# Will this change to a Trainium2 kernel pass its check?

The kernel runs 3 model parts in a row (gemma, jetmoe, whisper) on the 8 cores of one Trainium2 chip. It is written with Tile and Bass and kept as a source tree under src/, which a build step joins into one file. The check builds it, runs it in the instruction-level simulator with the race detector on, and compares the outputs with a reference. The source before the change passes.

## The change

~~~diff
--- a/src/common/arena.py
+++ b/src/common/arena.py
@@ -1,23 +1,30 @@
+import random
 from concourse import bass
 from src.common.types import BF16, F32, P, size_of
 SBUF_BYTES = 207 * 1024
 BANK_BYTES = 2048
 BANKS = 8
-def lay_out(buffers, start, limit):
-    placed, at = [], {}
-    for name, size, first, last in sorted(buffers, key=lambda b: -b[1]):
-        assert name not in at and first <= last, name
+def place_in_order(buffers, start):
+    placed, at, top = [], {}, start
+    for name, size, first, last in buffers:
         size = -(-size // 32) * 32
-        taken = sorted((o, o + s) for o, s, f, l in placed if f <= last and first <= l)
         offset = start
-        for lo, hi in taken:
+        for lo, hi in sorted((o, o + s) for o, s, f, l in placed if f <= last and first <= l):
             if offset + size <= lo:
                 break
             offset = max(offset, hi)
-        assert offset + size <= limit, f"arena: no room for {name} ({size} bytes)"
         placed.append((offset, size, first, last))
-        at[name] = (offset, size)
-    return at
+        at[name], top = (offset, size), max(top, offset + size)
+    return at, top
+def lay_out(buffers, start, limit):
+    assert len({b[0] for b in buffers}) == len(buffers) and all(b[2] <= b[3] for b in buffers)
+    chance = random.Random(1)
+    for spread in range(400):
+        order = sorted(buffers, key=lambda b: -b[1] * (1 + chance.random() * spread / 100))
+        at, top = place_in_order(order, start)
+        if top <= limit:
+            return at
+    raise AssertionError(f"arena: the buffers do not fit ({top} > {limit})")
 class Arena:
     def __init__(self, tc, ctx, stages, buffers, ring_bytes):
         index = {s: i for i, s in enumerate(stages)}
--- a/src/common/reduce.py
+++ b/src/common/reduce.py
@@ -16,19 +16,19 @@
                 part = kit.arena.tile(f"{layer}_recv", [P, half_width(width, h)], BF16, part=2 * j + h, parts=2 * BLOCKS)
                 self.recv[j, h] = part
         self.acc = None
-    def open(self):
-        self.kit.exchange.open(list(self.recv.values()))
+    def open(self, *others):
+        self.kit.exchange.open([*self.recv.values(), *others], len(self.recv) + 2 * len(others))
     def send_tile(self, j, h):
         return self.kit.arena.tile(f"{self.layer}_send", [P, half_width(self.width, h)], BF16, part=(2 * j + h) % 3, parts=3)
     def send(self, j, h, rows):
         self.kit.exchange.scatter(self.recv[j, h][:], rows[:], "R (S p) f -> S (R p) f")
-    def fold(self, j, h, banks):
+    def fold(self, steps, banks, first=True, last=True):
         kit = self.kit
-        if self.acc is None:
+        if first:
             self.acc = [kit.arena.bank(b, [P, STEP], F32) for b in banks]
-        first, last = (j, h) == (0, 0), (j, h) == (BLOCKS - 1, 1)
-        for i, lo, n in parts_of(self.width, h):
-            lhsT, rhs = kit.consts.fold[:, h * BLOCKS + j, :], self.recv[j, h][:, lo : lo + n]
-            product = kit.nc.tensor.matmul(self.acc[i][:, :n], lhsT, rhs, start=first, stop=last)
-        return product
+        for k, (j, h) in enumerate(steps):
+            for i, lo, n in parts_of(self.width, h):
+                lhsT, rhs = kit.consts.fold[:, h * BLOCKS + j, :], self.recv[j, h][:, lo : lo + n]
+                kit.nc.tensor.matmul(self.acc[i][:, :n], lhsT, rhs, start=first and k == 0, stop=last and k == len(steps) - 1)
+        return self.acc
 
--- a/src/common/stream.py
+++ b/src/common/stream.py
@@ -1,20 +1,20 @@
 from src.common.order import behind
 from src.common.types import BF16, P
-RING_BYTES = 120 * 1024
+RING_BYTES = 104 * 1024
 class Load:
-    def __init__(self, name, source, chunks, cols, rows=P, parts=None):
-        self.name, self.chunks, self.cols = name, chunks, cols
+    def __init__(self, name, source, chunks, cols, rows=P, parts=None, home=None):
+        self.name, self.chunks, self.cols, self.home = name, chunks, cols, home
         self.parts = parts or [(lambda t: t[:rows], source)]
         self.bytes = chunks * cols * 2
 def blocked(name, w, first, chunks, cols=None, rows=P):
     lo, hi = cols or (0, w.shape[-1])
     source = w[first * rows : (first + chunks) * rows, lo:hi].rearrange("(c p) n -> p c n", p=rows)
     return Load(name, source, chunks, hi - lo, rows)
-def striped(name, w, first, chunks, cols=None, base=0, count=None):
+def striped(name, w, first, chunks, cols=None, base=0, count=None, home=None):
     lo, hi = cols or (0, w.shape[-1])
     count = count or w.shape[0] // P
     source = w[base : base + P * count, lo:hi].rearrange("(p c) n -> p c n", p=P)[:, first : first + chunks, :]
-    return Load(name, source, chunks, hi - lo)
+    return Load(name, source, chunks, hi - lo, home=home)
 class Stream:
     def __init__(self, tc, arena, loads):
         self.tc, self.nc, self.arena, self.loads = tc, tc.nc, arena, loads
@@ -23,19 +23,21 @@
         for i, w in enumerate(loads):
             if at + w.bytes > RING_BYTES:
                 at = 0
-            self.place.append((at, at + w.bytes))
-            at += -(-w.bytes // 32) * 32
+            size = 0 if w.home else -(-w.bytes // 32) * 32
+            self.place.append((at, at + size))
+            at += size
             self.needs.append(self._before(i))
         assert len({w.name for w in loads}) == len(loads)
         self.done, self.tiles, self.next = set(), {}, 0
         self.held, self.gate = False, None
     def _before(self, i):
         lo, hi = self.place[i]
-        return [j for j in range(i) if self.place[j][0] < hi and lo < self.place[j][1]]
+        return [j for j in range(i) if max(lo, self.place[j][0]) < min(hi, self.place[j][1])]
     def fill(self):
         while not self.held and self.next < len(self.loads) and all(self.loads[j].name in self.done for j in self.needs[self.next]):
             w = self.loads[self.next]
-            t = self.arena.raw(w.name, self.arena.ring_at + self.place[self.next][0], [P, w.chunks, w.cols], BF16)
+            shape, at = [P, w.chunks, w.cols], self.arena.ring_at + self.place[self.next][0]
+            t = self.arena.tile(w.home, shape, BF16) if w.home else self.arena.raw(w.name, at, shape, BF16)
             for where, source in w.parts:
                 load = self.nc.sync.dma_start(out=where(t), in_=source)
                 if self.gate is not None:
--- a/src/gemma/attention.py
+++ b/src/gemma/attention.py
@@ -19,17 +19,14 @@
             self.mix(i)
             if i < 2:
                 self.scores(i + 2)
-            kit.fill(2)
+            kit.fill((2, 1, 0, 0)[i])
             self.project(i)
         kit.stream.hold()
         kit.stream.free("g_o0", "g_o1")
         kit.keep(g_ga2=kit.vectors.ready("g_ga2", 1.0), g_gm=kit.vectors.ready("g_gm", 1.0))
         post.open_gather(kit)
-        kit.fill(2)
-        for j in range(4):
-            for h in range(2):
-                self.sums.fold(j, h, (0, 1, 3))
-        kit.keep(g_o=self.sums.acc)
+        kit.fill(1)
+        kit.keep(g_o=self.sums.fold([(j, h) for j in range(4) for h in range(2)], (0, 1, 3)))
     def keys_of(self, i):
         first = max(0, i - 2)
         return first, i - first + 1
--- a/src/gemma/finish.py
+++ b/src/gemma/finish.py
@@ -26,6 +26,7 @@
             nc.scalar.activation(out=junk[part, :n], in_=rows[part, i * STEP : i * STEP + n], func=AF.Square, accum_out=small[part, 8 + i : 9 + i])
     post.add_normed(kit, kit["g_d"], kit["g_gm2"], kit["g_x2"], rows, y, small, 4, squares)
     nc.vector.tensor_reduce(out=small[:, 5:6], in_=small[:, 8:11], axis=AX.X, op=ALU.add)
+    kit.fill(2)
     total = norms.pair_sum(nc, arena, kit.consts, 4, small[:, 5:6])
     norms.rstd(nc, kit.consts, small[:, 6:7], total[:], NEXT_D, NEXT_EPS)
     norms.split_float(nc, x3[:, 0:1], x3[:, 1:2], small[:, 6:7])
--- a/src/gemma/mlp.py
+++ b/src/gemma/mlp.py
@@ -40,12 +40,10 @@
             evac.copy(send[:, lo : lo + width], ps[:])
         sums.send(j, h, send)
         if (j, h) == (3, 0):
-            for k in range(4):
-                sums.fold(k // 2, k % 2, (5, 6, 7))
+            sums.fold([(k // 2, k % 2) for k in range(4)], (5, 6, 7), last=False)
     stream.hold()
     stream.free(*[f"g_down{i}" for i in range(3)])
     finish.open_gather(kit)
-    for k in range(4, 8):
-        sums.fold(k // 2, k % 2, (5, 6, 7))
-    kit.keep(g_d=sums.acc)
+    kit.fill()
+    kit.keep(g_d=sums.fold([(k // 2, k % 2) for k in range(4, 8)], (5, 6, 7), first=False))
 
--- a/src/gemma/post.py
+++ b/src/gemma/post.py
@@ -33,7 +33,7 @@
     total = norms.pair_sum(nc, arena, kit.consts, 2, small[:, 5:6])
     norms.rstd(nc, kit.consts, small[:, 6:7], total[:], D, EPS)
     kit.keep(g_x2=x2)
-    kit.fill(2)
+    kit.fill(1)
     gather_turned(kit, h, x2, small[:, 6:7])
 def gather_turned(kit, h, x2, scale):
     nc, arena, gain = kit.nc, kit.arena, kit["g_gm"]
--- a/src/jetmoe/combine.py
+++ b/src/jetmoe/combine.py
@@ -1,28 +1,35 @@
 from src.common.matmul import group
-from src.common.reduce import SPLIT, RowSums, parts_of
+from src.common.reduce import BLOCKS, SPLIT, RowSums, parts_of
 from src.common.types import ALU, P
-from src.jetmoe import finish
 from src.jetmoe.config import D, SB
-def combine(kit):
-    nc, arena, stream = kit.nc, kit.arena, kit.stream
-    back, y, extra = kit["j_back"], kit["j_y"], stream.take("j_extra")
-    pairs = ((back[:, 0], y[:, 0]), (kit["j_hidS"][:, 1], y[:, 1]), (kit["j_hidS"][:SB, 0], stream.take("j_sd")[:SB, 0]))
-    sums = RowSums(kit, "j", D)
-    sums.open()
-    for j, h in [(j, h) for j in range(4) for h in range(2)]:
-        send, t = sums.send_tile(j, h), slice(j * P, (j + 1) * P)
+class Combine:
+    def __init__(self, kit):
+        self.kit = kit
+        self.sums = RowSums(kit, "j", D)
+    def piece(self, j, h, banks):
+        kit, nc = self.kit, self.kit.nc
+        back, y, extra = kit["j_back"], kit["j_y"], kit.stream.take("j_extra")
+        hid, t = kit["j_hid_head" if j == 0 else "j_hid_tail"], slice(j * P, (j + 1) * P)
+        own = t if j == 0 else slice((j - 1) * P, j * P)
+        pairs = ((back[:, 0, t], y[:, 0]), (hid[:, 1, own], y[:, 1]), (hid[:SB, 0, own], kit.stream.take("j_sd")[:SB, 0]))
+        send = self.sums.send_tile(j, h)
         for i, lo, width in parts_of(D, h):
             cols = slice(h * SPLIT + lo, h * SPLIT + lo + width)
-            ps = arena.bank((3 * h + i) % 4, [P, width])
-            group(nc, ps[:], [(lhsT[:, t], rhs[:, cols]) for lhsT, rhs in pairs])
+            ps = kit.arena.bank(banks[(3 * h + i) % len(banks)], [P, width])
+            group(nc, ps[:], [(lhsT, rhs[:, cols]) for lhsT, rhs in pairs])
             nc.vector.tensor_tensor(send[:, lo : lo + width], ps[:], extra[:, j, cols], op=ALU.add)
-        sums.send(j, h, send)
-        if (j, h) == (3, 0):
-            for k in range(4):
-                sums.fold(k // 2, k % 2, (5, 6, 7))
-    stream.free("j_sd", "j_extra")
-    finish.open_gather(kit)
-    for k in range(4, 8):
-        sums.fold(k // 2, k % 2, (5, 6, 7))
-    kit.keep(j_acc=sums.acc)
+            if i == 2:
+                self.sums.send(j, h, send)
+            yield
+    def head(self):
+        for h in range(2):
+            for _ in self.piece(0, h, (0, 1, 2, 3)):
+                pass
+    def tail(self):
+        for j in range(1, BLOCKS):
+            for h in range(2):
+                yield from self.piece(j, h, (4, 5))
+        self.kit.stream.free("j_sd", "j_extra")
+    def fold(self, blocks, banks):
+        return self.sums.fold([(j, h) for j in blocks for h in range(2)], banks)
 
--- a/src/jetmoe/finish.py
+++ b/src/jetmoe/finish.py
@@ -2,19 +2,20 @@
 from src.common.types import ALU, BF16, P
 from src.jetmoe.config import D
 NEXT_D = 1280
-def open_gather(kit):
-    x = kit.arena.tile("w_x", [P, NEXT_D], BF16)
-    kit.exchange.open([x], 2)
-    kit.keep(w_x=x)
-def finish(kit):
+def head(kit, sums):
     nc, arena, x3 = kit.nc, kit.arena, kit["x3"]
     x4 = arena.tile("x4", [P, SPLIT], BF16)
-    for i, acc in enumerate(kit["j_acc"]):
+    for i, acc in enumerate(sums):
         cols = slice(i * STEP, (i + 1) * STEP)
         nc.vector.tensor_tensor(x4[:, cols], acc[:], x3[:, cols], op=ALU.add)
     for half, (lo, n) in enumerate(((0, SPLIT), (SPLIT, NEXT_D - SPLIT))):
         kit.exchange.gather(kit["w_x"][:, lo : lo + n], x4[64 * half : 64 * half + 16, :n], "R p f -> S (R p) f")
     kit.keep(x4=x4)
+def tail(kit, sums):
+    x4 = kit["x4"]
+    for i, acc in enumerate(sums):
+        cols = slice(i * STEP, (i + 1) * STEP)
+        kit.nc.vector.tensor_tensor(x4[:, cols], acc[:], x4[:, cols], op=ALU.add)
 def gather_all(kit):
     x4, every = kit["x4"], kit["x4_all"]
     for half in range(2):
--- a/src/jetmoe/plan.py
+++ b/src/jetmoe/plan.py
@@ -14,19 +14,20 @@
     ("j_iota", SLOTS * 4, "g_up", "g_up"),
     ("j_pick", 4 * SLOTS * 2, "g_up", "j_gather"),
     ("j_weigh", 4 * SLOTS * 2, "g_up", "g_up"),
-    ("j_back", 2 * T * 2, "g_up", "j_sum"),
+    ("j_back", 2 * T * 2, "g_up", "w_self"),
     ("j_gm", DC * 4, "g_up", "j_shared"),
     ("j_gm_bf", DC * 2, "setup", "g_up"),
     ("j_scale", 16, "j_over", "j_gather"),
     ("j_h", 4 * D * 2, "j_over", "j_shared"),
     ("j_hTe", DC * SLOTS * 2, "j_gather", "j_up"),
-    ("j_hT", DC * T * 2, "j_gather", "j_shared"),
-    ("j_act", 4 * 1024, "j_shared", "j_up"),
-    ("j_hidS", 2 * T * 2, "j_shared", "j_sum"),
+    ("j_hT", DC * T * 2, "j_gather", "j_out"),
+    ("j_act", 4 * 1024, "j_shared", "j_out"),
+    ("j_hid_head", 2 * 128 * 2, "j_shared", "j_sum"),
+    ("j_hid_tail", 2 * 384 * 2, "j_sum", "w_self"),
     ("j_hid", FC * SLOTS * 2, "j_up", "j_down"),
     ("j_yT", 2 * 4 * SLOTS * 2, "j_down", "j_down"),
-    ("j_y", 2 * D * 2, "j_up", "j_sum"),
-    *buffers("j", "j_sum", "j_sum"),
+    ("j_y", 2 * D * 2, "j_up", "w_self"),
+    *buffers("j", "j_sum", "w_self"),
     *OVERFLOW,
     ("x4", SPLIT * 2, "j_out", "w_cross"),
 ]
@@ -34,7 +35,8 @@
 DOWN = tuple((4 * i, min(4, FC - 4 * i)) for i in range(6))
 def loads(ins, extra):
     gate, up, down, sd = (ins[f"jetmoe_w_{n}"] for n in ("gate", "up", "down", "sd"))
-    out = [blocked(f"j_{w}{i}", ins[f"jetmoe_w_{w}"], 8 * i, 8) for i in range(2) for w in ("sg", "su")]
+    shared = lambda part: [blocked(f"j_{w}{i}{part}", ins[f"jetmoe_w_{w}"], 8 * i, 8) for i in range(2) for w in ("sg", "su")]
+    out = shared("head")
     for g, (lo, hi) in enumerate(COLUMN_GROUPS):
         for i in range(2):
             out += [blocked(f"j_{n}{g}{i}", w[0], 8 * i, 8, (lo * 128, hi * 128)) for n, w in (("gate", gate), ("up", up))]
@@ -42,5 +44,6 @@
         out += [blocked(f"j_down{half}{i}", down[0], first, n, (1024 * half, 1024 * half + 1024)) for i, (first, n) in enumerate(DOWN)]
     out.append(Load("j_sd", sd[:SB, :].rearrange("(c p) n -> p c n", c=1), 1, D, rows=SB))
     out.append(Load("j_extra", extra[:, :, :], 4, D))
+    out += shared("tail")
     return out
 
--- a/src/jetmoe/shared.py
+++ b/src/jetmoe/shared.py
@@ -13,19 +13,21 @@
             last = nc.tensor.transpose(flipped[:, j * P : (j + 1) * P], self.h[:, j, c * P : (c + 1) * P], kit.consts.ident[:])
         self.evac.scaled(self.hT[:, c, :], flipped[:], kit["j_gm"][:, c : c + 1])
         return last
-    def hidden(self):
+    def hidden(self, part, lo, hi, banks):
         kit, nc, arena, stream = self.kit, self.kit.nc, self.kit.arena, self.kit.stream
-        hid = arena.tile("j_hidS", [P, 2, T], BF16)
-        weights = [[stream.take(f"j_{n}{i}") for i in range(2)] for n in ("sg", "su")]
-        for m, (lo, hi) in enumerate(((0, SB), (SU - P, SU))):
-            n = hi - lo
-            banks = [arena.bank(2 * m + i) for i in range(2)]
-            for ps, w in zip(banks, weights):
-                group(nc, ps[:n, :], [(w[c // 8][:, c % 8, lo:hi], self.hT[:, c, :]) for c in range(DC)])
-            act = arena.tile("j_act", [P, T], BF16, part=m, parts=4)
-            nc.scalar.activation(out=act[:n, :], in_=banks[0][:n, :], func=AF.Silu)
-            nc.vector.tensor_tensor(hid[:n, m, :], act[:n, :], banks[1][:n, :], op=ALU.mult)
-        nc.vector.tensor_copy(out=hid[:REST, 1, :], in_=kit["j_back"][:REST, 1, :])
-        stream.free("j_sg0", "j_sg1", "j_su0", "j_su1")
-        kit.keep(j_hidS=hid)
+        n = hi - lo
+        hid = arena.tile(f"j_hid_{part}", [P, 2, n], BF16)
+        kit.keep(**{f"j_hid_{part}": hid})
+        for m, (first, end) in enumerate(((0, SB), (SU - P, SU))):
+            rows, ps = end - first, [arena.bank(b, [P, n]) for b in banks]
+            for i, w in enumerate(("sg", "su")):
+                pairs = [(stream.take(f"j_{w}{c // 8}{part}")[:, c % 8, first:end], self.hT[:, c, lo:hi]) for c in range(DC)]
+                group(nc, ps[i][:rows, :], pairs)
+                if i == 1:
+                    act = arena.tile("j_act", [P, n], BF16, part=m, parts=4)
+                    nc.scalar.activation(out=act[:rows, :], in_=ps[0][:rows, :], func=AF.Silu)
+                    nc.vector.tensor_tensor(hid[:rows, m, :], act[:rows, :], ps[1][:rows, :], op=ALU.mult)
+                yield
+        nc.vector.tensor_copy(out=hid[:REST, 1, :], in_=kit["j_back"][:REST, 1, lo:hi])
+        stream.free(*[f"j_{w}{i}{part}" for w in ("sg", "su") for i in range(2)])
 
--- a/src/schedule.py
+++ b/src/schedule.py
@@ -4,13 +4,14 @@
 from src.common.exchange import Exchange
 from src.common.kit import Kit
 from src.common.stream import RING_BYTES, Stream
-from src.common.types import BF16, P
+from src.common.types import AF, BF16, P
 from src.common.vectors import Vectors
 from src.gemma import finish, mlp, plan, post, qkv, setup
 from src.gemma.attention import Attention
-from src.jetmoe import combine, experts, overflow, routing
+from src.jetmoe import experts, overflow, routing
 from src.jetmoe import finish as moe_finish
 from src.jetmoe import plan as moe_plan
+from src.jetmoe.combine import Combine
 from src.jetmoe.gather import Rows
 from src.jetmoe.shared import Shared
 from src.whisper import cross_attn, memory, self_attn
@@ -37,8 +38,7 @@
     kit.keep(j_extra=extra)
     with tc.manual_schedule():
         gemma(kit)
-        jetmoe(kit)
-        whisper(kit)
+        whisper(kit, jetmoe(kit))
         kit.exchange.close()
 def gemma(kit):
     setup.load_x(kit)
@@ -48,6 +48,7 @@
     kit.consts.finish()
     setup.masks(kit)
     qkv.project(kit)
+    kit.keep(w_banks=(4, 7))
     kit.filler = memory.steps(kit)
     whisper_setup.load_first(kit)
     kit.fill()
@@ -56,15 +57,17 @@
     whisper_setup.early(kit)
     Attention(kit).run()
     post.after_attention(kit)
-    kit.fill(99)
+    kit.fill(3)
     routing.route(kit)
     whisper_setup.load(kit)
     kit.keep(g_gm2=kit.vectors.ready("g_gm2", 1.0))
     overflow.clear(kit)
+    kit.keep(w_banks=(0, 1))
     mlp.up(kit)
     whisper_setup.constants(kit)
     mlp.down(kit)
     finish.finish(kit)
+    kit.fill(99)
 def jetmoe(kit):
     rows = Rows(kit)
     overflow.overflow(kit, rows, finish.PIECES)
@@ -76,15 +79,25 @@
             last = side.turn(c)
     finish.store(kit)
     kit.stream.resume(last)
-    side.hidden()
+    for _ in side.hidden("head", 0, P, (6, 7)):
+        pass
     experts.up(kit)
     experts.down(kit)
-    combine.combine(kit)
-    moe_finish.finish(kit)
-    whisper_setup.open_self(kit)
+    combine = Combine(kit)
+    combine.sums.open(*whisper_setup.self_buffers(kit))
+    combine.head()
+    kit.filler = side.hidden("tail", P, 4 * P, (0, 1))
+    kit.fill(2)
+    moe_finish.head(kit, combine.fold([0], (5, 6, 7)))
+    kit.fill(2)
+    kit.fill()
+    kit.nc.scalar.preload_act_table(AF.Exp)
     whisper_setup.bias_rows(kit)
-def whisper(kit):
+    kit.filler = combine.tail()
+    return combine
+def whisper(kit, combine):
     self_attn.attend(kit)
+    moe_finish.tail(kit, combine.fold([1, 2, 3], (5, 6, 7)))
     whisper_setup.open_cross(kit)
     moe_finish.gather_all(kit)
     cross_attn.attend(kit)
--- a/src/whisper/memory.py
+++ b/src/whisper/memory.py
@@ -2,7 +2,6 @@
 from src.common.types import BF16, P
 from src.whisper.config import D, DC, E, FRAMES, HC, HEADS
 HALF = FRAMES // 2
-BANKS = (4, 7)
 def steps(kit):
     arena = kit.arena
     cK, cV = arena.tile("w_cK", [E + 1, HEADS, FRAMES], BF16), arena.tile("w_cV", [P, 6, HEADS, E + 1], BF16)
@@ -10,14 +9,14 @@
     kit.nc.gpsimd.memset(cV[:, :, :, E : E + 1], 1.0)
     kit.keep(w_cK=cK, w_cV=cV)
     evac = Evacuate(kit.nc, "av")
-    rows = {t: load(kit, t) for t in range(2)}
+    rows = {t: load(kit, t) for t in range(3)}
     yield
     for half in range(2):
         memT = arena.tile("w_memT", [P, DC, HALF], BF16)
         for t in range(3):
             turn(kit, rows.pop(3 * half + t), t, memT, evac)
-            if 3 * half + t < 4:
-                rows[3 * half + t + 2] = load(kit, 3 * half + t + 2)
+            if half == 0:
+                rows[t + 3] = load(kit, t + 3)
             yield
         for m, n in enumerate((P, P, HC - 2 * P)):
             keys(kit, half, m, n, memT, evac)
@@ -27,27 +26,27 @@
             yield
     kit.stream.free("w_ck", "w_cv")
 def load(kit, tile):
-    rows = kit.arena.tile("w_frames", [P, D], BF16, part=tile % 2, parts=2)
+    rows = kit.arena.tile("w_frames", [P, D], BF16, part=tile % 3, parts=3)
     kit.nc.gpsimd.dma_start(out=rows[:], in_=kit.ins["whisper_mem"][tile * P : (tile + 1) * P, :])
     return rows
 def turn(kit, rows, t, memT, evac):
     nc, arena = kit.nc, kit.arena
     columns = rows[:].rearrange("t (p c) -> t c p", c=DC)
     for i in range(2):
-        flipped = arena.bank(BANKS[i], [P, DC // 2, P], BF16)
+        flipped = arena.bank(kit["w_banks"][i], [P, DC // 2, P], BF16)
         for c in range(5):
             nc.tensor.transpose(flipped[:, c, :], columns[:, 5 * i + c, :], kit.consts.ident[:])
         evac.copy(memT[:, 5 * i : 5 * i + 5, t * P : (t + 1) * P], flipped[:])
 def keys(kit, half, m, n, memT, evac):
     w = kit.stream.take("w_ck")
-    ps = kit.arena.bank(BANKS[m % 2], [P, HALF])
+    ps = kit.arena.bank(kit["w_banks"][m % 2], [P, HALF])
     group(kit.nc, ps[:n, :], [(w[:, c, m * P : m * P + n], memT[:, c, :]) for c in range(DC)])
     for i in range(n // E):
         rows, out = slice(i * E, (i + 1) * E), kit["w_cK"][:E, 2 * m + i, half * HALF : half * HALF + HALF]
         evac.shifted(out, ps[rows, :], kit["w_b_ck"][rows, m : m + 1])
 def values(kit, half, t, memT, evac):
     w = kit.stream.take("w_cv")
-    ps = kit.arena.bank(BANKS[t % 2], [P, HC])
+    ps = kit.arena.bank(kit["w_banks"][t % 2], [P, HC])
     group(kit.nc, ps[:], [(memT[:, c, t * P : (t + 1) * P], w[:, c, :]) for c in range(DC)])
     evac.copy(kit["w_cV"][:, 3 * half + t, :, :E], ps[:].rearrange("p (h e) -> p h e", h=HEADS))
 
--- a/src/whisper/plan.py
+++ b/src/whisper/plan.py
@@ -7,11 +7,13 @@
 BUFFERS = [
     *[(f"w_{n}_bf", DC * 2, "g_qkv", "g_down") for n in (*COLUMNS, *RAGGED, "b_up")],
     *[(f"w_{n}", DC * 4, "g_down", "w_mlp") for n in (*COLUMNS, *RAGGED[1:], "b_up")],
-    ("w_b_ck", 12, "g_attn", "g_post"),
+    ("w_b_ck", 12, "g_attn", "g_out"),
     *[(f"w_{n}", D * 2, "j_out", "w_mlp") for n in ROWS],
     ("w_mask", N * 4, "g_down", "w_self"),
-    ("w_frames", 2 * D * 2, "g_qkv", "g_post"),
-    ("w_memT", DC * FRAMES, "g_attn", "g_post"),
+    ("w_wck", DC * HC * 2, "g_front", "g_out"),
+    ("w_wcv", DC * HC * 2, "g_front", "g_out"),
+    ("w_frames", 3 * D * 2, "g_qkv", "g_post"),
+    ("w_memT", DC * FRAMES, "g_attn", "g_out"),
     ("w_cK", HEADS * FRAMES * 2, "g_qkv", "w_cross"),
     ("w_cV", 6 * HEADS * 65 * 2, "g_qkv", "w_cross"),
     ("w_x", D * 2, "j_sum", "w_self"),
@@ -26,9 +28,9 @@
     ("w_pT", HEADS * N * 2, "w_self", "w_self"),
     ("w_small", 4 * HEADS * 4, "w_self", "w_self"),
     ("w_mixT", 3 * N * 2, "w_self", "w_self"),
-    ("w_mixT_all", 8 * 3 * N * 2, "w_self", "w_self"),
+    ("w_mixT_all", 8 * 3 * N * 2, "j_sum", "w_self"),
     ("w_y", 2 * 160 * 2, "w_self", "w_co"),
-    ("w_y_all", D * 2, "w_self", "w_self"),
+    ("w_y_all", D * 2, "j_sum", "w_self"),
     ("w_xa", D * 4, "w_self", "w_self"),
     ("w_x5", D * 4, "w_self", "w_cross"),
     ("w_xc", D * 4, "w_cross", "w_co"),
@@ -52,7 +54,8 @@
 ]
 def loads(ins):
     w = {n: ins[f"whisper_w_{n}"] for n in ("q", "k", "v", "o", "cq", "ck", "cv", "co", "up", "down")}
-    out = [striped(f"w_{n}", w[n], 0, DC) for n in ("ck", "cv", "q", "k", "v")]
+    out = [striped(f"w_{n}", w[n], 0, DC, home=f"w_w{n}") for n in ("ck", "cv")]
+    out += [striped(f"w_{n}", w[n], 0, DC) for n in ("q", "k", "v")]
     groups = w["o"].rearrange("(g r) n -> g r n", g=4)
     parts = [(lambda t, g=g: t[:, 3 * g : 3 * g + 2], groups[g, :256, :].rearrange("(m p) n -> p m n", p=128)) for g in range(4)]
     parts += [(lambda t, g=g: t[:64, 3 * g + 2], groups[g, 256:, :]) for g in range(4)]
--- a/src/whisper/rows.py
+++ b/src/whisper/rows.py
@@ -2,10 +2,11 @@
 from src.common.matmul import Evacuate, group
 from src.common.types import ALU, BF16, F32, P
 from src.whisper.config import D, DC, EPS, N, PIECES
-def normed_turned(kit, x, gain, bias):
+def normed_turned(kit, x, gain, bias, fill=0):
     nc, arena = kit.nc, kit.arena
     hn = arena.tile("w_hn", [N, D], BF16)
     norms.layer_norm(nc, kit.consts, arena.tile("w_stats", [N, 26], F32), x, PIECES, hn[:], EPS)
+    kit.fill(fill)
     return turned(kit, "w_hT", hn[:], kit[bias], kit[gain])
 def turned(kit, name, rows, bias, gain=None):
     nc, arena = kit.nc, kit.arena
@@ -14,7 +15,7 @@
     for c in range(DC):
         nc.tensor.transpose(flipped[:, c, :], columns[:, c, :], kit.consts.ident[:N, :N])
     out = arena.tile(name, [P, DC, N], BF16)
-    evac = Evacuate(nc, "v")
+    evac = Evacuate(nc, "va")
     for c in range(DC):
         if gain is None:
             evac.shifted(out[:, c, :], flipped[:, c, :], bias[:, c : c + 1])
@@ -46,10 +47,9 @@
     nc, arena = kit.nc, kit.arena
     ps = arena.bank(bank, [P, 3, N])
     out = arena.tile(name, [P, 3, N], BF16)
-    evac = Evacuate(nc, "v")
     for m, n in enumerate((P, P, 64)):
         group(nc, ps[:n, m, :], [(w[:, c, m * P : m * P + n], hT[:, c, :]) for c in range(DC)])
-    for m, n in enumerate((P, P, 64)):
-        evac.shifted(out[:n, m, :], ps[:n, m, :], bias[:n, m : m + 1])
+    nc.vector.tensor_tensor(out[:, :2, :], ps[:, :2, :], bias[:, :2].unsqueeze(2).to_broadcast([P, 2, N]), op=ALU.add)
+    nc.vector.tensor_scalar(out[:64, 2, :], ps[:64, 2, :], bias[:64, 2:3], None, op0=ALU.add)
     return out
 
--- a/src/whisper/self_attn.py
+++ b/src/whisper/self_attn.py
@@ -5,7 +5,7 @@
 def project(kit):
     nc, arena, stream = kit.nc, kit.arena, kit.stream
     x = kit["w_x"][:N, :]
-    hT = rows.normed_turned(kit, x, "w_g_a", "w_b_a")
+    hT = rows.normed_turned(kit, x, "w_g_a", "w_b_a", fill=4)
     kit.keep(w_xa=rows.plus_bias(kit, "w_xa", x, "w_b_o"))
     qT = rows.heads(kit, "w_qT", stream.take("w_q"), hT, kit["w_b_q"], 1)
     kT = rows.heads(kit, "w_kT", stream.take("w_k"), hT, kit["w_b_k"], 2)
@@ -17,7 +17,7 @@
     return qT, kT, v
 def softmax(kit, qT, kT):
     nc, arena = kit.nc, kit.arena
-    banks = [arena.bank(4 + i, [P, 3, N]) for i in range(2)]
+    banks = [arena.bank(1 + i, [P, 3, N]) for i in range(2)]
     for h in range(HEADS):
         r, m = head(h)
         nc.tensor.matmul(banks[h % 2][:N, m, :], qT[r, m, :], kT[r, m, :], start=True, stop=True)
@@ -40,12 +40,13 @@
     nc, arena = kit.nc, kit.arena
     qT, kT, v = project(kit)
     p = softmax(kit, qT, kT)
-    flipped = arena.bank(6, [P, HEADS, N], BF16)
+    kit.fill(5)
+    flipped = arena.bank(3, [P, HEADS, N], BF16)
     for i in range(HEADS):
         nc.tensor.transpose(flipped[:N, i, :], p[:, i, :], kit.consts.ident[:N, :N])
     pT = arena.tile("w_pT", [N, HEADS, N], BF16)
     nc.vector.tensor_copy(out=pT[:], in_=flipped[:N])
-    mix = arena.bank(7, [P, 3, N])
+    mix = arena.bank(0, [P, 3, N])
     send = arena.tile("w_mixT", [P, 3, N], BF16)
     nc.gpsimd.memset(send[:], 0.0)
     for h in range(HEADS):
@@ -56,10 +57,12 @@
         Evacuate(nc, "v").shifted(send[:n, m, :], mix[:n, m, :], kit["w_b_v"][:n, m : m + 1])
     every, y_all = kit["w_mixT_all"], kit["w_y_all"]
     kit.exchange.gather(every[:], send[:].rearrange("p m t -> p (m t)"), "R p f -> S p R f")
+    kit.fill(6)
     mixT = every[:].rearrange("p r (m t) -> p r m t", m=3)
     w = kit.stream.take("w_o")
     pairs = [(mixT[:n, 2 * g, m, :], w[:n, 3 * g + m, :]) for g in range(4) for m, n in enumerate((P, P, 64))]
     rows.slice_to_all(kit, y_all, pairs, 0, 1)
     kit.stream.free("w_o")
+    kit.fill(99)
     kit.keep(w_x5=rows.add_rows(kit, "w_x5", y_all, kit["w_xa"]))
 
--- a/src/whisper/setup.py
+++ b/src/whisper/setup.py
@@ -23,10 +23,14 @@
         t = kit.arena.tile(f"w_{n}", [N, D], BF16)
         kit.nc.gpsimd.dma_start(out=t[:], in_=kit.ins[f"whisper_{n}"][:].partition_broadcast(N))
         kit.keep(**{f"w_{n}": t})
-def open_self(kit):
+def self_buffers(kit):
     arena = kit.arena
-    kit.keep(w_mixT_all=arena.tile("w_mixT_all", [P, CORES, 3 * N], BF16), w_y_all=arena.tile("w_y_all", [N, CORES, 160], BF16))
-    kit.exchange.open([kit["w_mixT_all"], kit["w_y_all"]])
+    kit.keep(
+        w_x=arena.tile("w_x", [P, D], BF16),
+        w_mixT_all=arena.tile("w_mixT_all", [P, CORES, 3 * N], BF16),
+        w_y_all=arena.tile("w_y_all", [N, CORES, 160], BF16),
+    )
+    return kit["w_x"], kit["w_mixT_all"], kit["w_y_all"]
 def open_cross(kit):
     arena = kit.arena
     kit.keep(
~~~

## Review

The diff moves gathers, fills and banks across stages. This look asks in which order the stages run before the change, which calls stand between the kit.fill calls, and what the schedule passes to Arena and Stream.

~~~text
$ cat -n src/schedule.py | sed -n '18,97p'
18	from src.whisper import plan as whisper_plan
19	from src.whisper import setup as whisper_setup
20	STAGES = ["setup", *plan.STAGES, *moe_plan.STAGES, *whisper_plan.STAGES, "end"]
21	HANDOVER = [
22	    ("x3", (2 + 1152) * 2, "g_out", "j_out"),
23	    ("x3_all", 6 * 3104, "g_down", "j_shared"),
24	    ("x4_all", 4 * 2048 * 2, "w_cross", "w_cross"),
25	]
26	def all_buffers():
27	    return consts.BUFFERS + plan.BUFFERS + moe_plan.BUFFERS + whisper_plan.BUFFERS + HANDOVER
28	def all_loads(ins, extra):
29	    whisper = whisper_plan.loads(ins)
30	    return plan.loads(ins, whisper[:2]) + moe_plan.loads(ins, extra) + whisper[2:]
31	def run(tc, ctx, ins, outs):
32	    nc = tc.nc
33	    arena = Arena(tc, ctx, STAGES, all_buffers(), RING_BYTES)
34	    extra = nc.dram_tensor("extra", [P, 4, 2048], BF16)
35	    stream = Stream(tc, arena, all_loads(ins, extra))
36	    kit = Kit(tc, nc, ins, outs, arena, Consts(nc, arena), stream, Exchange(tc), Vectors(nc, arena))
37	    kit.keep(j_extra=extra)
38	    with tc.manual_schedule():
39	        gemma(kit)
40	        jetmoe(kit)
41	        whisper(kit)
42	        kit.exchange.close()
43	def gemma(kit):
44	    setup.load_x(kit)
45	    setup.first_loads(kit)
46	    kit.stream.fill()
47	    setup.load_own(kit)
48	    kit.consts.finish()
49	    setup.masks(kit)
50	    qkv.project(kit)
51	    kit.filler = memory.steps(kit)
52	    whisper_setup.load_first(kit)
53	    kit.fill()
54	    setup.late_loads(kit)
55	    routing.load(kit)
56	    whisper_setup.early(kit)
57	    Attention(kit).run()
58	    post.after_attention(kit)
59	    kit.fill(99)
60	    routing.route(kit)
61	    whisper_setup.load(kit)
62	    kit.keep(g_gm2=kit.vectors.ready("g_gm2", 1.0))
63	    overflow.clear(kit)
64	    mlp.up(kit)
65	    whisper_setup.constants(kit)
66	    mlp.down(kit)
67	    finish.finish(kit)
68	def jetmoe(kit):
69	    rows = Rows(kit)
70	    overflow.overflow(kit, rows, finish.PIECES)
71	    rows.start()
72	    side = Shared(kit, rows.h)
73	    for i, half in finish.PIECES:
74	        for c in rows.normalize(i, half):
75	            rows.gather(c)
76	            last = side.turn(c)
77	    finish.store(kit)
78	    kit.stream.resume(last)
79	    side.hidden()
80	    experts.up(kit)
81	    experts.down(kit)
82	    combine.combine(kit)
83	    moe_finish.finish(kit)
84	    whisper_setup.open_self(kit)
85	    whisper_setup.bias_rows(kit)
86	def whisper(kit):
87	    self_attn.attend(kit)
88	    whisper_setup.open_cross(kit)
89	    moe_finish.gather_all(kit)
90	    cross_attn.attend(kit)
91	    whisper_mlp.run(kit)
~~~

Order before: memory.steps starts at line 51 and kit.fill(99) at line 59 drains it before routing; the change instead stretches it to after finish.finish with banks 0 and 1. This look, from the memory.py hunks, asks how many steps the generator yields, and which tiles and banks each step writes or reads.

~~~text
$ cat -n src/whisper/memory.py | sed -n '1,55p'
1	from src.common.matmul import Evacuate, group
2	from src.common.types import BF16, P
3	from src.whisper.config import D, DC, E, FRAMES, HC, HEADS
4	HALF = FRAMES // 2
5	BANKS = (4, 7)
6	def steps(kit):
7	    arena = kit.arena
8	    cK, cV = arena.tile("w_cK", [E + 1, HEADS, FRAMES], BF16), arena.tile("w_cV", [P, 6, HEADS, E + 1], BF16)
9	    kit.nc.gpsimd.memset(cK[E : E + 1], 1.0)
10	    kit.nc.gpsimd.memset(cV[:, :, :, E : E + 1], 1.0)
11	    kit.keep(w_cK=cK, w_cV=cV)
12	    evac = Evacuate(kit.nc, "av")
13	    rows = {t: load(kit, t) for t in range(2)}
14	    yield
15	    for half in range(2):
16	        memT = arena.tile("w_memT", [P, DC, HALF], BF16)
17	        for t in range(3):
18	            turn(kit, rows.pop(3 * half + t), t, memT, evac)
19	            if 3 * half + t < 4:
20	                rows[3 * half + t + 2] = load(kit, 3 * half + t + 2)
21	            yield
22	        for m, n in enumerate((P, P, HC - 2 * P)):
23	            keys(kit, half, m, n, memT, evac)
24	            yield
25	        for t in range(3):
26	            values(kit, half, t, memT, evac)
27	            yield
28	    kit.stream.free("w_ck", "w_cv")
29	def load(kit, tile):
30	    rows = kit.arena.tile("w_frames", [P, D], BF16, part=tile % 2, parts=2)
31	    kit.nc.gpsimd.dma_start(out=rows[:], in_=kit.ins["whisper_mem"][tile * P : (tile + 1) * P, :])
32	    return rows
33	def turn(kit, rows, t, memT, evac):
34	    nc, arena = kit.nc, kit.arena
35	    columns = rows[:].rearrange("t (p c) -> t c p", c=DC)
36	    for i in range(2):
37	        flipped = arena.bank(BANKS[i], [P, DC // 2, P], BF16)
38	        for c in range(5):
39	            nc.tensor.transpose(flipped[:, c, :], columns[:, 5 * i + c, :], kit.consts.ident[:])
40	        evac.copy(memT[:, 5 * i : 5 * i + 5, t * P : (t + 1) * P], flipped[:])
41	def keys(kit, half, m, n, memT, evac):
42	    w = kit.stream.take("w_ck")
43	    ps = kit.arena.bank(BANKS[m % 2], [P, HALF])
44	    group(kit.nc, ps[:n, :], [(w[:, c, m * P : m * P + n], memT[:, c, :]) for c in range(DC)])
45	    for i in range(n // E):
46	        rows, out = slice(i * E, (i + 1) * E), kit["w_cK"][:E, 2 * m + i, half * HALF : half * HALF + HALF]
47	        evac.shifted(out, ps[rows, :], kit["w_b_ck"][rows, m : m + 1])
48	def values(kit, half, t, memT, evac):
49	    w = kit.stream.take("w_cv")
50	    ps = kit.arena.bank(BANKS[t % 2], [P, HC])
51	    group(kit.nc, ps[:], [(memT[:, c, t * P : (t + 1) * P], w[:, c, :]) for c in range(DC)])
52	    evac.copy(kit["w_cV"][:, 3 * half + t, :, :E], ps[:].rearrange("p (h e) -> p h e", h=HEADS))
~~~

memory.py lines 13 to 28 show 19 yields: one start, then three turns, three keys, three values per half. The w_frames range in the whisper plan still ends at g_post after the change, while the turns of half 1 may slide later. This grep asks where kit.fill and w_b_ck stand over src/, and what names the kit filler.

~~~text
$ grep -rnE 'kit\.fill|def fill|filler|w_b_ck|b_ck|w_frames|w_memT|open_gather' src
src/jetmoe/finish.py:5:def open_gather(kit):
src/jetmoe/combine.py:24:    finish.open_gather(kit)
src/whisper/setup.py:14:    kit.keep(w_b_ck=kit.vectors.ready("w_b_ck"))
src/whisper/plan.py:5:RAGGED = ("b_ck", "b_q", "b_k", "b_v", "b_cq")
src/whisper/plan.py:10:    ("w_b_ck", 12, "g_attn", "g_post"),
src/whisper/plan.py:13:    ("w_frames", 2 * D * 2, "g_qkv", "g_post"),
src/whisper/plan.py:14:    ("w_memT", DC * FRAMES, "g_attn", "g_post"),
src/whisper/memory.py:16:        memT = arena.tile("w_memT", [P, DC, HALF], BF16)
src/whisper/memory.py:30:    rows = kit.arena.tile("w_frames", [P, D], BF16, part=tile % 2, parts=2)
src/whisper/memory.py:47:        evac.shifted(out, ps[rows, :], kit["w_b_ck"][rows, m : m + 1])
src/schedule.py:51:    kit.filler = memory.steps(kit)
src/schedule.py:53:    kit.fill()
src/schedule.py:59:    kit.fill(99)
src/gemma/mlp.py:47:    finish.open_gather(kit)
src/gemma/finish.py:9:def open_gather(kit):
src/gemma/attention.py:17:        kit.fill(2)
src/gemma/attention.py:22:            kit.fill(2)
src/gemma/attention.py:27:        post.open_gather(kit)
src/gemma/attention.py:28:        kit.fill(2)
src/gemma/post.py:12:    kit.fill(2)
src/gemma/post.py:18:def open_gather(kit):
src/gemma/post.py:36:    kit.fill(2)
src/common/kit.py:14:    filler: Any = None
src/common/kit.py:20:    def fill(self, steps=1):
src/common/kit.py:22:            if self.filler is not None and next(self.filler, "end") == "end":
src/common/kit.py:23:                self.filler = None
src/common/stream.py:35:    def fill(self):
~~~

This look asks how Arena places tiles, whether it refuses a late tile, and how it orders a new tile after older ones on the same bytes or bank.

~~~text
$ cat -n src/common/arena.py | sed -n '1,80p'
1	from concourse import bass
2	from src.common.types import BF16, F32, P, size_of
3	SBUF_BYTES = 207 * 1024
4	BANK_BYTES = 2048
5	BANKS = 8
6	def lay_out(buffers, start, limit):
7	    placed, at = [], {}
8	    for name, size, first, last in sorted(buffers, key=lambda b: -b[1]):
9	        assert name not in at and first <= last, name
10	        size = -(-size // 32) * 32
11	        taken = sorted((o, o + s) for o, s, f, l in placed if f <= last and first <= l)
12	        offset = start
13	        for lo, hi in taken:
14	            if offset + size <= lo:
15	                break
16	            offset = max(offset, hi)
17	        assert offset + size <= limit, f"arena: no room for {name} ({size} bytes)"
18	        placed.append((offset, size, first, last))
19	        at[name] = (offset, size)
20	    return at
21	class Arena:
22	    def __init__(self, tc, ctx, stages, buffers, ring_bytes):
23	        index = {s: i for i, s in enumerate(stages)}
24	        self.ring_at = 0
25	        self.at = lay_out([(n, b, index[f], index[l]) for n, b, f, l in buffers], ring_bytes, SBUF_BYTES)
26	        self.pool = ctx.enter_context(tc.tile_pool(name="arena", bufs=1))
27	        self.psum = ctx.enter_context(tc.tile_pool(name="banks", bufs=1, space=bass.MemoryType.PSUM))
28	        self.made = 0
29	    def _tag(self, name):
30	        self.made += 1
31	        return f"{name}_{self.made}"
32	    def tile(self, name, shape, dtype, part=0, parts=1):
33	        offset, size = self.at[name]
34	        step = size // parts // 32 * 32
35	        assert size_of(shape, dtype) <= step, (name, shape, step)
36	        tag = self._tag(name)
37	        return self.pool.tile(list(shape), dtype, name=tag, tag=tag, offset=offset + part * step)
38	    def raw(self, name, offset, shape, dtype):
39	        tag = self._tag(name)
40	        return self.pool.tile(list(shape), dtype, name=tag, tag=tag, offset=offset)
41	    def bank(self, i, shape=(P, 512), dtype=F32, banks=1):
42	        assert size_of(shape, dtype) <= banks * BANK_BYTES and i + banks <= BANKS
43	        tag = self._tag(f"bank{i}")
44	        return self.psum.tile(list(shape), dtype, name=tag, tag=tag, offset=i * BANK_BYTES)
~~~

Arena lines 6 to 20 place by stage range and nothing in lines 32 to 37 ties a tile to its range. Whether the reads of w_frames for half 1 slide past schedule line 59 is not counted yet; its plan row ends at g_post. This look asks which stages follow g_post and which buffers begin there.

~~~text
$ cat -n src/gemma/plan.py | sed -n '1,80p'
1	from src.common.reduce import SPLIT, STEP, buffers
2	from src.common.stream import blocked, striped
3	from src.gemma.config import D, DC, FC, T
4	STAGES = ["g_front", "g_qkv", "g_attn", "g_fold", "g_post", "g_up", "g_down", "g_out"]
5	BUFFERS = [
6	    *[(f"g_in{t}", D * 2, "setup", "g_front") for t in range(4)],
7	    ("g_junk", D * 2, "g_front", "g_front"),
8	    ("g_stats", 64, "g_front", "g_qkv"),
9	    ("g_scale_row", T * 4, "g_front", "g_front"),
10	    ("g_diag", 4 * 128 * 4, "g_front", "g_front"),
11	    ("g_hT", DC * T * 2, "g_front", "g_qkv"),
12	    ("g_cos", T * 2, "setup", "g_front"),
13	    ("g_sin", T * 2, "setup", "g_front"),
14	    ("g_cosT", T * 4, "g_front", "g_qkv"),
15	    ("g_sinT", T * 4, "g_front", "g_qkv"),
16	    ("g_rope", 4 * T * 4, "g_qkv", "g_qkv"),
17	    ("g_qT", 2 * T * 2, "g_qkv", "g_attn"),
18	    ("g_kT", 2 * T * 2, "g_qkv", "g_attn"),
19	    ("g_v", 4 * 256 * 2, "g_qkv", "g_attn"),
20	    ("g_near", 128 * 4, "setup", "g_attn"),
21	    ("g_far", 128 * 4, "setup", "g_attn"),
22	    ("g_tanh", 2 * 384 * 4, "g_attn", "g_attn"),
23	    ("g_p", 2 * 384 * 2, "g_attn", "g_attn"),
24	    ("g_pT", 2 * 384 * 2, "g_attn", "g_attn"),
25	    ("g_small", 4 * 32, "g_attn", "g_attn"),
26	    ("g_mixT", 4 * 2 * 128 * 2, "g_attn", "g_attn"),
27	    ("g_own", SPLIT * 2, "setup", "g_post"),
28	    ("g_ga", DC * 4, "g_front", "g_front"),
29	    ("g_ga_bf", DC * 2, "setup", "g_front"),
30	    ("g_gm", DC * 4, "g_fold", "g_post"),
31	    ("g_gm_bf", DC * 2, "g_qkv", "g_fold"),
32	    ("g_ga2", SPLIT * 4, "g_fold", "g_post"),
33	    ("g_ga2_bf", SPLIT * 2, "g_qkv", "g_fold"),
34	    ("g_gm2", SPLIT * 4, "g_up", "g_out"),
35	    ("g_gm2_bf", SPLIT * 2, "g_qkv", "g_up"),
36	    *buffers("g_o", "g_attn", "g_fold"),
37	    ("g_x2", SPLIT * 4, "g_post", "g_out"),
38	    ("g_y", SPLIT * 4, "g_post", "g_post"),
39	    ("g_h2", SPLIT * 2, "g_post", "g_post"),
40	    ("g_post", 96, "g_post", "g_post"),
41	    ("g_hsend", DC * 64 * 2, "g_post", "g_up"),
42	    ("g_h2T", DC * T * 2, "g_fold", "g_up"),
43	    ("g_gelu", 3 * T * 2, "g_up", "g_up"),
44	    ("g_hidT", FC * T * 2, "g_up", "g_down"),
45	    *buffers("g_d", "g_down", "g_down"),
46	    ("g_y2", SPLIT * 4, "g_out", "g_out"),
47	    ("g_end", 96, "g_out", "g_out"),
48	    ("g_endjunk", STEP * 2, "g_out", "g_out"),
49	]
50	def loads(ins, memory):
51	    w = {n: ins[f"gemma_w_{n}"] for n in ("q", "k", "v", "o", "gate", "up", "down")}
52	    out = [striped(f"g_{n}{i}", w[n], 9 * i, 9) for i in range(2) for n in ("k", "q")]
53	    out += [striped(f"g_v{i}", w["v"], 9 * i, 9) for i in range(2)]
54	    out += [blocked(f"g_o{i}", w["o"], 0, 2, (SPLIT * i, SPLIT * i + SPLIT)) for i in range(2)]
55	    out += memory
56	    for g in range(3):
57	        for h in range(2):
58	            out += [striped(f"g_{n}{g}{h}", w[n], 3 * g, 3, base=h * SPLIT, count=9) for n in ("gate", "up")]
59	    out += [blocked(f"g_down{i}", w["down"], 3 * i, 3) for i in range(3)]
60	    return out
~~~

Gemma plan line 4 puts g_up, g_down, g_out after g_post; g_hidT (line 44) runs g_up to g_down. The count of steps before g_up decides which frames are read late. The earlier grep also showed kit.fill at attention.py line 17, outside the hunk; this look asks whether it stands in a loop.

~~~text
$ cat -n src/gemma/attention.py | sed -n '8,34p'
8	        self.kit = kit
9	        self.sums = RowSums(kit, "g_o", D)
10	        self.evac = Evacuate(kit.nc, "av")
11	        self.s, self.p = {}, {}
12	    def run(self):
13	        kit = self.kit
14	        self.sums.open()
15	        self.scores(0)
16	        self.scores(1)
17	        kit.fill(2)
18	        for i in range(4):
19	            self.mix(i)
20	            if i < 2:
21	                self.scores(i + 2)
22	            kit.fill(2)
23	            self.project(i)
24	        kit.stream.hold()
25	        kit.stream.free("g_o0", "g_o1")
26	        kit.keep(g_ga2=kit.vectors.ready("g_ga2", 1.0), g_gm=kit.vectors.ready("g_gm", 1.0))
27	        post.open_gather(kit)
28	        kit.fill(2)
29	        for j in range(4):
30	            for h in range(2):
31	                self.sums.fold(j, h, (0, 1, 3))
32	        kit.keep(g_o=self.sums.acc)
33	    def keys_of(self, i):
34	        first = max(0, i - 2)
~~~

Line 17 stands outside the loop, so the new count is 1+2+2+1+1 = 7, plus 2 and 1 in post.py, plus 3: 13 steps, all three late turns before routing; w_frames is closed. Next, the diff opens w_x, w_mixT_all and w_y_all with count 8+2*3. This look asks what open counts and who waits.

~~~text
$ cat -n src/common/exchange.py | sed -n '1,80p'
1	from src.common.types import CORES
2	GROUPS = [list(range(CORES))]
3	class Exchange:
4	    def __init__(self, tc):
5	        self.tc, self.context, self.cc, self.used = tc, None, None, 0
6	    def open(self, outs, sems=None):
7	        self.close()
8	        sems = len(outs) if sems is None else sems
9	        self.context = self.tc.collective(replica_groups=GROUPS, shared_outs=[o[:] for o in outs], sems=sems)
10	        self.cc, self.used = self.context.__enter__(), 0
11	    def close(self):
12	        if self.context is not None:
13	            self.context.__exit__(None, None, None)
14	            self.context = None
15	    def _sem(self):
16	        self.used += 1
17	        return self.cc.sems[self.used - 1]
18	    def scatter(self, recv, send, pattern):
19	        sem = self._sem()
20	        inc = self.cc.remote_dma_broadcast_einops(recv, send, remote_sem=sem, rearrange=pattern, sizes={"S": CORES})
21	        self.cc.wait_inc(sem, inc, acquire=[recv])
22	    def gather(self, recv, send, pattern, sizes=None):
23	        sem = self._sem()
24	        inc = self.cc.remote_dma_broadcast_einops(recv, send, remote_sem=sem, repeat=pattern, sizes=sizes or {})
25	        self.cc.wait_inc(sem, inc, acquire=[recv])
~~~

exchange.py lines 15 to 25 take a fresh semaphore index per transfer, and self.used starts at 0 per open; eight scatters, two w_x gathers and the self-attention gathers must stay within 14. This grep asks where the library defines collective, sems and wait_inc, and whether a limit or barrier is stated.

~~~text
$ grep -rnE 'def collective|def wait_inc|shared_outs|sems[ :=\[].*(len|range|max|int)|def remote_dma_broadcast_einops' lib/concourse
(library or docs, not printed)
~~~

The grep did not settle whether open waits for peers, so that stays open. post.py holds two fills per the diff and earlier grep. This look asks which banks and tiles it holds across them.

~~~text
$ cat -n src/gemma/post.py | sed -n '1,60p'
1	from src.common import norms
2	from src.common.reduce import SPLIT, STEP
3	from src.common.types import ALU, AX, BF16, CORES, F32, P
4	from src.gemma.config import D, EPS
5	def add_normed(kit, acc, gain, residual, out, y, small, bank, squares):
6	    nc = kit.nc
7	    for i, a in enumerate(acc):
8	        norms.sum_squares(nc, nc.scalar, y[:, i * STEP : (i + 1) * STEP], a[:], small[:, i : i + 1])
9	    nc.vector.tensor_reduce(out=small[:, 3:4], in_=small[:, 0:3], axis=AX.X, op=ALU.add)
10	    total = norms.pair_sum(nc, kit.arena, kit.consts, bank, small[:, 3:4])
11	    norms.rstd(nc, kit.consts, small[:, 4:5], total[:], D, EPS)
12	    kit.fill(2)
13	    for i, a in enumerate(acc):
14	        cols = slice(i * STEP, (i + 1) * STEP)
15	        nc.vector.scalar_tensor_tensor(y[:, cols], a[:], small[:, 4:5], gain[:, cols], op0=ALU.mult, op1=ALU.mult)
16	        nc.vector.tensor_tensor(out[:, cols], y[:, cols], residual[:, cols], op=ALU.add)
17	        squares(i)
18	def open_gather(kit):
19	    every = [kit.arena.tile("g_h2T", [P, CORES, 6, 64], BF16, part=g, parts=3) for g in range(3)]
20	    kit.exchange.open(every)
21	    kit.keep(g_h2T=every)
22	def after_attention(kit):
23	    nc, arena = kit.nc, kit.arena
24	    x2 = arena.tile("g_x2", [P, SPLIT], F32)
25	    y = arena.tile("g_y", [P, SPLIT], F32)
26	    small = arena.tile("g_post", [P, 16], F32)
27	    h = arena.tile("g_h2", [P, SPLIT], BF16)
28	    def squares(i):
29	        cols = slice(i * STEP, (i + 1) * STEP)
30	        norms.sum_squares(nc, nc.scalar, h[:, cols], x2[:, cols], small[:, 8 + i : 9 + i])
31	    add_normed(kit, kit["g_o"], kit["g_ga2"], kit["g_own"], x2, y, small, 2, squares)
32	    nc.vector.tensor_reduce(out=small[:, 5:6], in_=small[:, 8:11], axis=AX.X, op=ALU.add)
33	    total = norms.pair_sum(nc, arena, kit.consts, 2, small[:, 5:6])
34	    norms.rstd(nc, kit.consts, small[:, 6:7], total[:], D, EPS)
35	    kit.keep(g_x2=x2)
36	    kit.fill(2)
37	    gather_turned(kit, h, x2, small[:, 6:7])
38	def gather_turned(kit, h, x2, scale):
39	    nc, arena, gain = kit.nc, kit.arena, kit["g_gm"]
40	    every = kit["g_h2T"]
41	    nc.vector.tensor_scalar(h[:], x2[:], scale, None, op0=ALU.mult)
42	    columns = h[:].rearrange("q (p c) -> q c p", c=9)
43	    for g in range(3):
44	        flipped = arena.bank(5 + g % 2, [P, 3, 2, 64], BF16)
45	        for c in range(3):
46	            nc.tensor.transpose(flipped[:, c].rearrange("p h q -> p (h q)"), columns[:, 3 * g + c, :], kit.consts.ident[:])
47	        send = arena.tile("g_hsend", [P, 2, 3, 64], BF16, part=g, parts=3)
48	        for half in range(2):
49	            at = half * 9 + 3 * g
50	            by = gain[:, at : at + 3].unsqueeze(2).to_broadcast([P, 3, 64])
51	            nc.vector.tensor_tensor(send[:, half], flipped[:, :, half, :], by, op=ALU.mult)
52	        out = every[g][:].rearrange("p r c q -> p r (c q)")
53	        kit.exchange.gather(out, send[:].rearrange("p h c q -> p (h c q)"), "R p f -> S p R f")
~~~

add_normed is shared: finish.py calls it with bank 4 and accumulators 5, 6, 7 (diff hunks). Lines 12 to 15 read acc after the fill, so bank 7 would collide, but w_banks is (0, 1) by then: closed. Next hazard: tail loads behind j_sd and j_extra in the smaller ring. What sizes has the plan?

~~~text
$ cat -n src/jetmoe/plan.py | sed -n '1,46p'
1	from src.common.reduce import SPLIT, buffers
2	from src.common.stream import Load, blocked
3	from src.jetmoe.config import D, DC, FC, SB, SLOTS, T
4	from src.jetmoe.overflow import BUFFERS as OVERFLOW
5	STAGES = ["j_over", "j_gather", "j_shared", "j_up", "j_down", "j_sum", "j_out"]
6	BUFFERS = [
7	    ("j_gates", 16, "g_up", "j_over"),
8	    ("j_place", 16, "g_up", "j_over"),
9	    ("j_total", 32, "g_up", "j_over"),
10	    ("j_gates_bf", 8, "setup", "g_up"),
11	    ("j_route", 32 * 4, "g_up", "g_up"),
12	    ("j_count", 64, "g_up", "g_up"),
13	    ("j_tri", 512, "g_up", "g_up"),
14	    ("j_iota", SLOTS * 4, "g_up", "g_up"),
15	    ("j_pick", 4 * SLOTS * 2, "g_up", "j_gather"),
16	    ("j_weigh", 4 * SLOTS * 2, "g_up", "g_up"),
17	    ("j_back", 2 * T * 2, "g_up", "j_sum"),
18	    ("j_gm", DC * 4, "g_up", "j_shared"),
19	    ("j_gm_bf", DC * 2, "setup", "g_up"),
20	    ("j_scale", 16, "j_over", "j_gather"),
21	    ("j_h", 4 * D * 2, "j_over", "j_shared"),
22	    ("j_hTe", DC * SLOTS * 2, "j_gather", "j_up"),
23	    ("j_hT", DC * T * 2, "j_gather", "j_shared"),
24	    ("j_act", 4 * 1024, "j_shared", "j_up"),
25	    ("j_hidS", 2 * T * 2, "j_shared", "j_sum"),
26	    ("j_hid", FC * SLOTS * 2, "j_up", "j_down"),
27	    ("j_yT", 2 * 4 * SLOTS * 2, "j_down", "j_down"),
28	    ("j_y", 2 * D * 2, "j_up", "j_sum"),
29	    *buffers("j", "j_sum", "j_sum"),
30	    *OVERFLOW,
31	    ("x4", SPLIT * 2, "j_out", "w_cross"),
32	]
33	COLUMN_GROUPS = ((0, 4), (4, 8), (8, 12), (12, 17), (17, 22))
34	DOWN = tuple((4 * i, min(4, FC - 4 * i)) for i in range(6))
35	def loads(ins, extra):
36	    gate, up, down, sd = (ins[f"jetmoe_w_{n}"] for n in ("gate", "up", "down", "sd"))
37	    out = [blocked(f"j_{w}{i}", ins[f"jetmoe_w_{w}"], 8 * i, 8) for i in range(2) for w in ("sg", "su")]
38	    for g, (lo, hi) in enumerate(COLUMN_GROUPS):
39	        for i in range(2):
40	            out += [blocked(f"j_{n}{g}{i}", w[0], 8 * i, 8, (lo * 128, hi * 128)) for n, w in (("gate", gate), ("up", up))]
41	    for half in range(2):
42	        out += [blocked(f"j_down{half}{i}", down[0], first, n, (1024 * half, 1024 * half + 1024)) for i, (first, n) in enumerate(DOWN)]
43	    out.append(Load("j_sd", sd[:SB, :].rearrange("(c p) n -> p c n", c=1), 1, D, rows=SB))
44	    out.append(Load("j_extra", extra[:, :, :], 4, D))
45	    return out
~~~

In the plan, gates are 8192 or 10240 bytes, j_sd and j_extra 4096 plus 16384; tail loads follow them. Whether they wrap depends on their own width and on the loads before them, not worked out here. Next hazard: stream.fill at schedule line 46 makes the home tiles before g_front. Does any buffer end at setup, so that it may share their bytes?

~~~text
$ grep -rnE '"setup"|^(SU|SB|REST|SLOTS|HC|D|DC|FC|T|N|HEADS|E|FRAMES)\b.*=' src
src/jetmoe/config.py:1:T, D, HIDDEN, SHARED = 512, 2048, 2816, 1408
src/jetmoe/config.py:2:DC = D // 128
src/jetmoe/config.py:3:FC = HIDDEN // 128
src/jetmoe/config.py:4:SLOTS = 160
src/jetmoe/config.py:5:REST = SLOTS - 128
src/jetmoe/config.py:6:SU = SHARED // 8
src/jetmoe/config.py:7:SB = SU - (128 - REST)
src/jetmoe/plan.py:10:    ("j_gates_bf", 8, "setup", "g_up"),
src/jetmoe/plan.py:19:    ("j_gm_bf", DC * 2, "setup", "g_up"),
src/whisper/config.py:1:N, D, HEADS, E, FRAMES = 96, 1280, 5, 64, 768
src/whisper/config.py:2:DC = D // 128
src/whisper/config.py:3:HC = HEADS * E
src/whisper/config.py:4:FC = 5120 // 8 // 128
src/schedule.py:20:STAGES = ["setup", *plan.STAGES, *moe_plan.STAGES, *whisper_plan.STAGES, "end"]
src/gemma/config.py:1:T, D, E, HIDDEN = 512, 2304, 256, 9216
src/gemma/config.py:2:DC = D // 128
src/gemma/config.py:3:FC = HIDDEN // 8 // 128
src/gemma/plan.py:6:    *[(f"g_in{t}", D * 2, "setup", "g_front") for t in range(4)],
src/gemma/plan.py:12:    ("g_cos", T * 2, "setup", "g_front"),
src/gemma/plan.py:13:    ("g_sin", T * 2, "setup", "g_front"),
src/gemma/plan.py:20:    ("g_near", 128 * 4, "setup", "g_attn"),
src/gemma/plan.py:21:    ("g_far", 128 * 4, "setup", "g_attn"),
src/gemma/plan.py:27:    ("g_own", SPLIT * 2, "setup", "g_post"),
src/gemma/plan.py:29:    ("g_ga_bf", DC * 2, "setup", "g_front"),
src/common/consts.py:3:    ("ident", P * 2, "setup", "end"),
src/common/consts.py:4:    ("ones", P * 4, "setup", "g_qkv"),
src/common/consts.py:5:    ("fold", 8 * P * 2, "setup", "end"),
src/common/consts.py:6:    ("lane", 16 * 2, "setup", "end"),
src/common/consts.py:7:    ("pair", P * 4, "setup", "end"),
src/common/consts.py:8:    ("neghalf", 32, "setup", "end"),
~~~

The src-wide grep shows no row of the form setup, setup, so home tiles made early share no bytes with such a row; SU is 1408 // 8 = 176 and N is 96. This last look asks whether preload_act_table is used elsewhere, how Evacuate shifts, and which banks self-attention and the row helpers take.

~~~text
$ grep -rnE 'preload_act_table|class Evacuate|def (shifted|scaled|slice_to_all|keep)|(heads|slice_to_all)\(kit.*[0-9]|(whisper/(rows|self_attn)|common/norms).*bank\(|= *(kit\.)?arena\.bank\(' src
src/jetmoe/experts.py:33:            ps = arena.bank(m, [P, SLOTS])
src/jetmoe/experts.py:39:            flipped = arena.bank(4 + 2 * (g % 2) + k, [P, 4, P], BF16)
src/jetmoe/routing.py:20:        flipped = arena.bank(6 + k, [P, T], BF16)
src/jetmoe/routing.py:39:    before = arena.bank(7, [P, 4])
src/jetmoe/routing.py:47:    sums = arena.bank(6, [P, 4])
src/jetmoe/overflow.py:46:    flipped = arena.bank(0, [P, T], BF16)
src/jetmoe/overflow.py:52:        ps = arena.bank(2 + c % 2, [P, MORE])
src/jetmoe/overflow.py:66:            ps = arena.bank(i, [P, MORE])
src/jetmoe/overflow.py:79:        ps = arena.bank(0, [P, MORE])
src/jetmoe/overflow.py:83:        flipped = arena.bank(1, [P, P], BF16)
src/jetmoe/overflow.py:90:            out = arena.bank(2 + j % 2, [P, P])
src/jetmoe/shared.py:11:        flipped = kit.arena.bank(4 + c % 2, [P, T], BF16)
src/jetmoe/combine.py:16:            ps = arena.bank((3 * h + i) % 4, [P, width])
src/jetmoe/gather.py:28:        ps = kit.arena.bank(c % 4, [P, SLOTS])
src/whisper/cross_attn.py:15:    out = arena.bank(0, [P, HEADS, E + 1])
src/whisper/cross_attn.py:24:    ps = kit.arena.bank(1, [P, 3, N])
src/whisper/cross_attn.py:35:    low = arena.bank(1, [P, HEADS, N])
src/whisper/cross_attn.py:37:        s = arena.bank((2, 4, 6)[h % 3], [P, 2, 512], banks=2)
src/whisper/cross_attn.py:46:    s = arena.bank((2, 4, 6)[h % 3], [P, 2, 512], banks=2)
src/whisper/cross_attn.py:87:    rows.slice_to_all(kit, y_all, [(mixT[:, c, :], w[:, c, :]) for c in range(DC)], 1, 1)
src/whisper/mlp.py:10:    ps = arena.bank(1, [P, FC, N])
src/whisper/mlp.py:35:        ps = arena.bank(5 + i, [P, hi - lo])
src/whisper/rows.py:12:    flipped = arena.bank(0, [P, DC, N], BF16)
src/whisper/rows.py:27:        ps = kit.arena.bank(first_bank + i, [P, hi - lo])
src/whisper/rows.py:31:def slice_to_all(kit, every, pairs, part, bank):
src/whisper/rows.py:32:    ps = kit.arena.bank(bank, [P, 160])
src/whisper/rows.py:47:    ps = arena.bank(bank, [P, 3, N])
src/whisper/memory.py:37:        flipped = arena.bank(BANKS[i], [P, DC // 2, P], BF16)
src/whisper/memory.py:43:    ps = kit.arena.bank(BANKS[m % 2], [P, HALF])
src/whisper/memory.py:50:    ps = kit.arena.bank(BANKS[t % 2], [P, HC])
src/whisper/self_attn.py:10:    qT = rows.heads(kit, "w_qT", stream.take("w_q"), hT, kit["w_b_q"], 1)
src/whisper/self_attn.py:11:    kT = rows.heads(kit, "w_kT", stream.take("w_k"), hT, kit["w_b_k"], 2)
src/whisper/self_attn.py:13:    ps, w = arena.bank(3, [P, HC]), stream.take("w_v")
src/whisper/self_attn.py:43:    flipped = arena.bank(6, [P, HEADS, N], BF16)
src/whisper/self_attn.py:48:    mix = arena.bank(7, [P, 3, N])
src/whisper/self_attn.py:62:    rows.slice_to_all(kit, y_all, pairs, 0, 1)
src/gemma/mlp.py:36:            ps = arena.bank((3 * h + i) % 4, [P, width])
src/gemma/front.py:13:        flipped = kit.arena.bank((0, 1)[c % 2], [P, T], BF16)
src/gemma/front.py:28:        scales = arena.bank(7, [P, 4, P])
src/gemma/front.py:34:            flipped = arena.bank(6, [P, 4, P], BF16)
(51 lines in all)
~~~

The grep printed the helpers' banks: rows.heads take 1 and 2, values 3, turned 0. It did not show Evacuate or any earlier use of preload_act_table, and the arena fit was not computed; these stay open. The banks and the w_frames range were worked through, the semaphore count in part; whether the tail loads wrap in the ring was not. Does the changed kernel pass?

## Verdict

1. The change stretches memory.steps into the MLP and finish, splits combine, moves ck/cv out of the ring, and opens one collective for 14 semaphores.
2. Frames: attention.py:17 lies outside the loop. Steps 1+2+2+1+1, then 2+1 in post.py, then 3 make 13, so all six turns run before routing; the w_frames row ending at g_post holds. w_memT, w_b_ck and the home tiles now run to g_out, where fill(99) stands.
3. Heaviest risk: post.py:12 fills inside add_normed, and lines 13-15 read acc afterwards. In finish acc is banks 5, 6, 7, and bank 7 of the old pair (4, 7) would block. kit.keep(w_banks=(0, 1)) precedes mlp.up, so nothing collides. After attention acc is 0, 1, 3 against 4, 7.
4. Combine tail uses banks 4, 5; self-attention uses 0-3 (rows.py:12, self_attn.py:10-13, hunks); fold 5-7 follows fill(99).
5. Semaphores: exchange.py:15-17 gives each transfer its own; 8 scatters, 2 for w_x and, likely, 1 each for the two others stay under 14.
6. Ring: zero-size home loads overlap nothing; tail weights follow j_sd and j_extra, likely without touching them. No buffer is setup-only, so early home tiles meet no such row.
7. Open: arena fit over 400 orders, preload_act_table, Evacuate "va", collective entry. Each likely holds.

Forecast: passes.

## The check

~~~text
tile_stack_gemma_jetmoe_whisper.py: 39 modules, 1719 lines
Relative error of output 0 in the simulator: 6.087e-03
Relative error of output 1 in the simulator: 7.199e-03
Relative error of output 2 in the simulator: 8.683e-03
1 passed
~~~

## What the pass rests on

The check passed with three relative errors below 1e-2, which leaves open why. The choice weighed most in the trace is the second w_banks line in schedule.py, ahead of mlp.up. This run asks what happens when the memory steps keep banks 4 and 7 inside the second add_normed.

The line kit.keep(w_banks=(0, 1)) before mlp.up keeps the late memory steps off the Gemma MLP accumulators in banks 5, 6 and 7. By the step count, add_normed in finish.finish runs step keys with m=1 at its fill(2), between the squares and the line 15 reads of acc. Without the line that step takes bank 7, where the third accumulator still has a reader to come. Its tile should wait for a release that depends on instructions placed after it, so Tile's scheduler should likely find a deadlock at the build.

~~~diff
--- a/src/schedule.py
+++ b/src/schedule.py
@@ -62,7 +62,6 @@
     whisper_setup.load(kit)
     kit.keep(g_gm2=kit.vectors.ready("g_gm2", 1.0))
     overflow.clear(kit)
-    kit.keep(w_banks=(0, 1))
     mlp.up(kit)
     whisper_setup.constants(kit)
     mlp.down(kit)
~~~

Deadlock from Tile's scheduler at the build, before any core runs: a bank 7 tile of memory.py keys waits for the third g_d accumulator, which post.py line 15 still reads later.

~~~text
tile_stack_gemma_jetmoe_whisper.py: 39 modules, 1718 lines
E   concourse.bass_interp.DeadlockException: Deadlock detected!
E   Tile bank7_354_1962 (needed by I-1963, InstMatmult from src/common/matmul.py:5) is waiting for a slot of tag 'bank7_354' (without tag= or offset=, a tile's tag is its name) of pool 'banks' (bufs=1); live tiles on the bytes of that tag's free slots: bank7_337_1868.
E   If tiles on the same bytes must be live at the same time, give one of them other bytes, for example with offset= or a larger ring window.
Core 0 deadlocked waiting for tile slot bank7_354_1962 (space=PSUM, bytes=262144, tag=Some("bank7_354_banks_98")) in I-1963
(cores stuck: [0]; every core's waits and its program are in check.log)
1 failed
~~~

## Why

The changed kernel passes, and one thing it rests on is kit.keep(w_banks=(0, 1)) before mlp.up in src/schedule.py. By the step count, steps of src/whisper/memory.py now run at the fill(2) in add_normed (src/gemma/post.py, line 12) during finish.finish, while line 15 has yet to read the g_d accumulators in banks 5, 6 and 7. Without the line, Tile's scheduler stopped the build: a new bank 7 tile, needed by a matmul, waited for a slot where bank7_337_1868 was live. These are likely the keys tile with m=1 and the third accumulator; the message names neither. The runs do not isolate ring order, arena fit or semaphore count. Here, memory steps held with banks apart from the accumulators read after the fill, and failed when both used bank 7.

Read before the verdict: src/schedule.py:18-97, src/whisper/memory.py:1-55, src/common/arena.py:1-80, src/gemma/plan.py:1-80, src/gemma/attention.py:8-34, src/common/exchange.py:1-80, src/gemma/post.py:1-60, src/jetmoe/plan.py:1-46.
